# Will this change to a Trainium2 kernel pass its check?

The kernel runs 3 model parts in a row (whispe, codegen350, persimmon) on the 8 cores of one Trainium2 chip. It is written with Tile and Bass and kept as a source tree under src/, which a build step joins into one file. The check builds it, runs it in the instruction-level simulator with the race detector on, and compares the outputs with a reference. The source before the change passes.

## The change

~~~diff
--- a/src/persimmon/down.py
+++ b/src/persimmon/down.py
@@ -1,20 +1,27 @@
 from src.common.dims import COLS, P
+from src.common.pipe import Pipe
+from src.common.planner import ACT, DVE, PE
 from src.persimmon.config import HT, IN
 BANKS = (4, 5, 6, 7)
+NAME = "persimmon.down"
 def run(kit, n, channel):
     nc, live = kit.nc, kit.live
-    part = kit.sb("persimmon.part")
-    w = kit.stream.get(f"persimmon.down{n}").rearrange("p (k c) -> p k c", c=COLS)
-    for t in range(2):
-        ps = kit.ps("persimmon.down", BANKS, (P, COLS))
-        for m in range(HT):
-            nc.tensor.matmul(ps[:], lhsT=live.hid3[:, m, t * P : (t + 1) * P], rhs=w[:, m, :], start=m == 0, stop=m == HT - 1)
-        last = t == 1 and n == IN // COLS - 1
-        half = COLS // 2
-        if last:
-            nc.vector.tensor_copy(part[:, t, :half], ps[:, :half])
-            nc.scalar.copy(part[:, t, half:], ps[:, half:])
-        else:
-            (nc.scalar.copy if t else nc.vector.tensor_copy)(part[:, t, :], ps[:])
+    part, slot = kit.sb("persimmon.part"), kit.stream.get(f"persimmon.down{n}")
+    w = slot.rearrange("p (k c) -> p k c", c=COLS)
+    work = [(t, engine, cols, kit.ps("persimmon.down", BANKS, (P, COLS))) for t in range(2) for engine, cols in shares(n, t)]
+    with Pipe(kit, f"{NAME}{n % 2}", (PE, ACT, DVE)) as pipe:
+        for t, engine, cols, ps in work:
+            out = ps[:, : cols.stop - cols.start]
+            for m in range(HT):
+                lhs, last = live.hid3[:, m, t * P : (t + 1) * P], m == HT - 1
+                call = lambda: nc.tensor.matmul(out, lhsT=lhs, rhs=w[:, m, cols], start=m == 0, stop=last)
+                mark = pipe.run(PE, call, [live.hid3, slot, ps], [], last)
+            copy = nc.scalar.copy if engine is ACT else nc.vector.tensor_copy
+            pipe.run(engine, lambda: copy(part[:, t, cols], out), [ps, part], [mark])
     return channel.swap(live.got3[n][:], part[:], "R (S p) t c -> S (R p) t c")
+def shares(n, t):
+    half = COLS // 2
+    if (n, t) == (IN // COLS - 1, 1):
+        return [(DVE, slice(0, half)), (ACT, slice(half, COLS))]
+    return [(ACT if t else DVE, slice(0, COLS))]
 
--- a/src/persimmon/finish.py
+++ b/src/persimmon/finish.py
@@ -1,6 +1,6 @@
 from src.common.dims import COLS, CORES, HALF, OWN, P
 from src.persimmon.config import IN
-BANK = 0
+BANKS = (0, 2)
 def buffers(kit):
     live = kit.live
     live.y2, live.y2all = kit.sb("y2"), kit.sb("y2all")
@@ -8,17 +8,18 @@
     return [t[:] for t in (*live.got3, live.y2all)]
 def run(kit, n):
     nc, live = kit.nc, kit.live
+    half, k = COLS // 2, 2 * OWN + 1
     if n == 0:
-        live.sum3 = kit.ps("persimmon.sum", [BANK], (P, COLS))
+        live.sum3 = [kit.ps("persimmon.sum", [b], (P, half)) for b in BANKS]
     rows, own = slice(n * OWN, (n + 1) * OWN), slice(OWN, 2 * OWN)
-    ps = live.sum3[rows, :]
-    k = 2 * OWN + 1
-    nc.tensor.matmul(ps, lhsT=kit.consts.pick2[:k, own], rhs=live.y1[:k, n * COLS : (n + 1) * COLS], start=True, stop=False)
-    for t in range(2):
-        nc.tensor.matmul(ps, lhsT=kit.consts.fold[:, t * OWN : (t + 1) * OWN], rhs=live.got3[n][:, t, :], start=False, stop=t == 1)
-    half = COLS // 2
-    nc.vector.tensor_copy(live.y2[rows, :half], ps[:, :half])
-    nc.scalar.copy(live.y2[rows, half:], ps[:, half:])
+    for h, ps in enumerate(live.sum3):
+        cols = slice(h * half, (h + 1) * half)
+        rhs = live.y1[:k, n * COLS + h * half : n * COLS + (h + 1) * half]
+        nc.tensor.matmul(ps[rows, :], lhsT=kit.consts.pick2[:k, own], rhs=rhs, start=True, stop=False)
+        for t in range(2):
+            fold = kit.consts.fold[:, t * OWN : (t + 1) * OWN]
+            nc.tensor.matmul(ps[rows, :], lhsT=fold, rhs=live.got3[n][:, t, cols], start=False, stop=t == 1)
+        (nc.scalar.copy if h else nc.vector.tensor_copy)(live.y2[rows, cols], ps[rows, :])
 def store(kit, n, channel):
     nc, live = kit.nc, kit.live
     rows = slice(n * OWN, (n + 1) * OWN)
--- a/src/persimmon/flow.py
+++ b/src/persimmon/flow.py
@@ -4,10 +4,9 @@
 from src.common.dims import COLS
 from src.common.exchange import Channel
 from src.persimmon import down, enter, finish, up
-from src.persimmon.config import HT, IN
+from src.persimmon.config import IN
 from src.whispe import finish as finish1
 LAST_WAIT = 8
-EARLY = 1
 SUMS = (4, 5)
 LAG = 2
 def run(kit):
@@ -20,10 +19,8 @@
         finish2.send(kit, FIRST, channel)
         finish1.store(kit)
         finish2.store(kit, FIRST)
-        for m in range(HT):
-            up.run(kit, m)
-            if m == EARLY:
-                rows2(kit)
+        up.run(kit)
+        rows2(kit)
         kit.arena.stage("persimmon.down")
         for n in range(chunks):
             down.run(kit, n, channel)
--- a/src/persimmon/up.py
+++ b/src/persimmon/up.py
@@ -1,13 +1,26 @@
 from src.common.dims import ACTF, ALU, BLOCK, KT, P
+from src.common.pipe import Pipe
+from src.common.planner import ACT, DVE, PE
+from src.persimmon.config import HT
 BANKS = (0, 1, 2, 3)
-def run(kit, m):
+RELUS = 3
+NAME = "persimmon.up"
+def run(kit):
     nc, live = kit.nc, kit.live
-    if m == 0:
-        live.hid3 = kit.sb("persimmon.hid")
-    ps = kit.ps("persimmon.up", BANKS, (P, BLOCK))
-    for k in range(KT):
-        nc.tensor.matmul(ps[:], lhsT=live.w[:, k, m * P : (m + 1) * P], rhs=live.ng[:, k, :], start=k == 0, stop=k == KT - 1)
-    r = kit.sb("persimmon.r")
-    nc.scalar.activation(r[:], ps[:], ACTF.Relu, bias=live.bias[:, m : m + 1])
-    nc.vector.tensor_tensor(live.hid3[:, m, :], r[:], r[:], ALU.mult)
+    hid = live.hid3 = kit.sb("persimmon.hid")
+    ps = [kit.ps("persimmon.up", [b], (P, BLOCK)) for b in BANKS]
+    r = [kit.sb("persimmon.r") for _ in range(RELUS)]
+    filled, relus, squares = {}, {}, {}
+    with Pipe(kit, NAME, (PE, ACT, DVE)) as pipe:
+        for m in range(HT):
+            out, mid = ps[m % len(ps)], r[m % RELUS]
+            for k in range(KT):
+                lhs, last = live.w[:, k, m * P : (m + 1) * P], k == KT - 1
+                call = lambda: nc.tensor.matmul(out[:], lhsT=lhs, rhs=live.ng[:, k, :], start=k == 0, stop=last)
+                mark = pipe.run(PE, call, [live.w, live.ng, out], [relus[m - len(ps)]] if m >= len(ps) else [], last)
+            filled[m] = mark
+            call = lambda: nc.scalar.activation(mid[:], out[:], ACTF.Relu, bias=live.bias[:, m : m + 1])
+            relus[m] = pipe.run(ACT, call, [out, mid, live.bias], [filled[m]] + ([squares[m - RELUS]] if m >= RELUS else []))
+            call = lambda: nc.vector.tensor_tensor(hid[:, m, :], mid[:], mid[:], ALU.mult)
+            squares[m] = pipe.run(DVE, call, [mid, hid], [relus[m]])
 
~~~

## Review

The diff wraps the matmuls, copies and activations of src/persimmon/up.py and src/persimmon/down.py in a class named Pipe. This look starts from that name: where is Pipe defined, and which other files of src/ already use it or its run method?

~~~text
$ grep -rnE 'Pipe\b|pipe\.|persimmon\.(up|down|sum|hid|r|part)\b' src
src/common/pipe.py:2:class Pipe:
src/whispe/ffn.py:2:from src.common.pipe import Pipe
src/whispe/ffn.py:19:        return self.pipe.run(PE, call, tiles, needs, mark)
src/whispe/ffn.py:36:            mark = self.pipe.run(ACT, call, [ps, hid, cols], needs, m == PER - 1)
src/whispe/ffn.py:54:    pipe = Pipe(kit, NAME, (PE, ACT))
src/persimmon/down.py:6:    part = kit.sb("persimmon.part")
src/persimmon/down.py:7:    w = kit.stream.get(f"persimmon.down{n}").rearrange("p (k c) -> p k c", c=COLS)
src/persimmon/down.py:9:        ps = kit.ps("persimmon.down", BANKS, (P, COLS))
src/persimmon/config.py:13:    out = [Load(f"persimmon.up{u}", "codegen350.run", [up[:, h + PAIR * u : h + PAIR * (u + 1), :] for h in (0, half)]) for u in range(half // PAIR)]
src/persimmon/config.py:14:    return out + [Load(f"persimmon.down{n}", "persimmon.down", [down[:, :, n * COLS : (n + 1) * COLS]]) for n in range(IN // COLS)]
src/persimmon/flow.py:14:    kit.arena.stage("persimmon.up")
src/persimmon/flow.py:27:        kit.arena.stage("persimmon.down")
src/persimmon/merge.py:7:    slot = kit.stream.get(f"persimmon.up{k // PAIR}").rearrange("p (k c) -> p k c", c=HIDDEN)
src/persimmon/plan.py:4:STAGES = ["persimmon.up", "persimmon.down"]
src/persimmon/plan.py:16:    Buf("persimmon.r", (P, BLOCK), F32, UP, UP, 3),
src/persimmon/plan.py:17:    Buf("persimmon.hid", (P, HT, BLOCK), BF16, UP, DOWN),
src/persimmon/plan.py:18:    Buf("persimmon.part", (P, 2, COLS), BF16, DOWN, DOWN, 4),
src/persimmon/up.py:6:        live.hid3 = kit.sb("persimmon.hid")
src/persimmon/up.py:7:    ps = kit.ps("persimmon.up", BANKS, (P, BLOCK))
src/persimmon/up.py:10:    r = kit.sb("persimmon.r")
src/persimmon/finish.py:12:        live.sum3 = kit.ps("persimmon.sum", [BANK], (P, COLS))
~~~

The grep showed that Pipe is defined in src/common/pipe.py line 2 and that src/whispe/ffn.py uses it with engines PE and ACT. This look follows from that definition: how does Pipe order its calls, what does the mark argument do, and which semaphores does it increment and clear?

~~~text
$ cat -n src/common/pipe.py | sed -n '1,60p'
1	from src.common.planner import ACT, DVE, PE
2	class Pipe:
3	    def __init__(self, kit, name, engines):
4	        nc = kit.nc
5	        handles = {PE: nc.tensor, ACT: nc.scalar, DVE: nc.vector}
6	        self.kit, self.name, self.engines = kit, name, {e: handles[e] for e in engines}
7	        self.sems = {e: kit.sem(f"{name}.{e}") for e in engines}
8	        self.count = dict.fromkeys(engines, 0)
9	        self.seen, self.open, self.last = {}, {e: [] for e in engines}, {}
10	    def __enter__(self):
11	        self.done = {}
12	        self.guard = self.kit.tc.tile_critical(name=self.name.replace(".", "_"), done=self.done)
13	        self.guard.__enter__()
14	        return self
15	    def __exit__(self, *error):
16	        assert error[0] or not any(self.open.values()), f"{self.name}: unmarked uses"
17	        for (engine, _), (count, tile) in self.last.items():
18	            self.done.setdefault((self.sems[engine], count), []).append(tile)
19	        for engine, count in self.count.items():
20	            self.done.setdefault((self.sems[engine], count), [])
21	        return self.guard.__exit__(*error)
22	    def run(self, engine, call, tiles, needs=(), mark=True):
23	        for other, count in needs:
24	            if self.seen.get((engine, other), 0) < count:
25	                self.engines[engine].wait_ge(self.sems[other], count)
26	                self.seen[engine, other] = count
27	        ins = call()
28	        self.open[engine] += tiles
29	        if not mark:
30	            return None
31	        ins.then_inc(self.sems[engine], 1)
32	        self.count[engine] += 1
33	        for tile in self.open[engine]:
34	            self.last[engine, id(tile)] = (self.count[engine], tile[:])
35	        self.open[engine] = []
36	        return engine, self.count[engine]
~~~

The same grep showed src/whispe/ffn.py as the user of Pipe at lines 19, 36 and 54, so it is the tree's model for tiles, needs and marks. How does that file list its tiles and needs, and which semaphore name and count limits does it rely on?

~~~text
$ cat -n src/whispe/ffn.py | sed -n '1,75p'
1	from src.common.dims import ACTF, COLS, KT, P, WIDTH
2	from src.common.pipe import Pipe
3	from src.common.planner import ACT, PE
4	from src.whispe.config import CHUNK, CHUNKS, ROWS
5	UP, DOWN = (3, 4, 5), (6, 7)
6	PER = CHUNK // P
7	ORDER = [k for half in zip(range(KT // 2), range(KT // 2, KT)) for k in half]
8	NAME = "whispe.ffn"
9	class Mlp:
10	    def __init__(self, kit, pipe):
11	        self.kit, self.pipe, live = kit, pipe, kit.live
12	        self.ps = [kit.ps("whispe.up", [b], (P, PER, ROWS)) for b in UP]
13	        self.hid = [kit.sb("whispe.hid") for _ in UP]
14	        live.down = [kit.ps("whispe.down", [b], (ROWS, COLS)) for b in DOWN]
15	        self.filled, self.gelus, self.downs = {}, {}, {}
16	        self.consts = [kit.consts.tile, kit.consts.eye_tile]
17	    def matmul(self, out, lhs, rhs, tiles, start, stop, needs=(), mark=False):
18	        call = lambda: self.kit.nc.tensor.matmul(out, lhsT=lhs, rhs=rhs, start=start, stop=stop, skip_group_check=True)
19	        return self.pipe.run(PE, call, tiles, needs, mark)
20	    def up(self, c):
21	        slot, ps, h2 = self.kit.stream.get(f"whispe.up{c}"), self.ps[c % len(UP)], self.kit.live.h2
22	        w = slot.rearrange("p (k c) -> p k c", c=CHUNK)
23	        needs = [self.gelus[c - len(UP)]] if c >= len(UP) else []
24	        for m in range(PER):
25	            for n, k in enumerate(ORDER):
26	                last = m == PER - 1 and n == KT - 1
27	                lhs = w[:, k, m * P : (m + 1) * P]
28	                mark = self.matmul(ps[:, m, :], lhs, h2[:, k, :], [slot, ps, h2], n == 0, n == KT - 1, needs, last)
29	        self.filled[c] = mark
30	    def gelu(self, c):
31	        ps, hid, cols = self.ps[c % len(UP)], self.hid[c % len(UP)], self.kit.vecs.tile("whispe_b_up")
32	        needs = [self.filled[c]] + ([self.downs[c - len(UP)]] if c >= len(UP) else [])
33	        for m in range(PER):
34	            bias = self.kit.vecs.col("whispe_b_up", c * PER + m)
35	            call = lambda: self.kit.nc.scalar.activation(hid[:, m, :], ps[:, m, :], ACTF.Gelu_apprx_tanh, bias=bias)
36	            mark = self.pipe.run(ACT, call, [ps, hid, cols], needs, m == PER - 1)
37	        self.gelus[c] = mark
38	    def residual(self):
39	        live, consts = self.kit.live, self.kit.consts
40	        for n, ps in enumerate(live.down):
41	            cols = slice(n * COLS, (n + 1) * COLS)
42	            self.matmul(ps[:], consts.pick3[: ROWS + 1, :], live.hi[: ROWS + 1, cols], [ps, live.hi] + self.consts, True, False)
43	            self.matmul(ps[:], consts.eye[:ROWS, :ROWS], live.lo[:, cols], [ps, live.lo], False, False, mark=True)
44	    def down(self, c):
45	        slot, hid = self.kit.stream.get(f"whispe.down{c}"), self.hid[c % len(UP)]
46	        w = slot.rearrange("p (k c) -> p k c", c=WIDTH)
47	        for n, ps in enumerate(self.kit.live.down):
48	            for m in range(PER):
49	                end = m == PER - 1
50	                rhs = w[:, m, n * COLS : (n + 1) * COLS]
51	                mark = self.matmul(ps[:], hid[:, m, :], rhs, [slot, hid, ps], False, end and c == CHUNKS - 1, [self.gelus[c]], end)
52	        self.downs[c] = mark
53	def run(kit):
54	    pipe = Pipe(kit, NAME, (PE, ACT))
55	    mlp = Mlp(kit, pipe)
56	    with pipe:
57	        for c in range(CHUNKS + 1):
58	            if c < CHUNKS:
59	                mlp.up(c)
60	                mlp.gelu(c)
61	            if c == 0:
62	                mlp.residual()
63	            else:
64	                mlp.down(c - 1)
~~~

pipe.py lines 7 to 8 fetch each semaphore through kit.sem by name while the Python count restarts at zero, and lines 25 and 31 wait and increment on it. ffn.py makes one Pipe, whereas the changed down.py reuses two names by n % 2. Hazards so far: stale semaphore counts, PSUM banks 0, 2, 4 and 5 shared, and lost waits. Where are semaphores made and cleared?

~~~text
$ grep -rnE 'def (sem|sb|ps|get|stage|take|swap)\b|\.sem\(|sem_clear|clear|tile_critical|alloc_semaphore|release' src
src/common/kit.py:11:    def sem(self, name):
src/common/kit.py:13:            self.sems[name] = self.tc.alloc_semaphore(name.replace(".", "_"))
src/common/kit.py:15:    def sb(self, name):
src/common/kit.py:17:    def ps(self, name, banks, shape, **kw):
src/common/arena.py:49:    def stage(self, name):
src/common/arena.py:52:    def take(self, name):
src/common/pipe.py:7:        self.sems = {e: kit.sem(f"{name}.{e}") for e in engines}
src/common/pipe.py:12:        self.guard = self.kit.tc.tile_critical(name=self.name.replace(".", "_"), done=self.done)
src/common/stream.py:19:        self.sems = [kit.tc.alloc_semaphore(f"stream{i}") for i in range(SEMS)]
src/common/stream.py:23:        with self.kit.tc.tile_critical(name="fetch", done={(sem, TICKS * len(pairs)): [tile[:]]}) as section:
src/common/stream.py:45:    def get(self, name):
src/common/exchange.py:21:    def swap(self, dst, src, pattern, **sizes):
~~~

The second part of the question is how Tile treats a section opened by tile_critical with a done map, as pipe.py line 12 does. Which lines of the library define that section and its entry and exit waits?

~~~text
$ grep -rnE 'tile_critical|done\b.*=|critical' lib/concourse
(library or docs, not printed)
~~~

The library grep pointed to lib/concourse/tile_rust.pyi, which holds the semaphore allocation text and the tile_critical signature. The src grep showed kit.sem at src/common/kit.py line 11 with no clear matched in src/. How does a section with a done map order its body at entry, at exit, and on a reused semaphore?

~~~text
$ cat -n lib/concourse/tile_rust.pyi | sed -n '845,915p'
(library or docs, not printed)
~~~

The src grep pointed to src/common/kit.py lines 11 to 17 for sem, sb and ps. Does kit.sem return one handle per name without clearing it, and how does kit.ps place a tile in the listed banks and order it after the former tenant?

~~~text
$ cat -n src/common/kit.py | sed -n '1,50p'
1	from types import SimpleNamespace
2	from src.common.arena import Arena
3	from src.common.stream import Stream
4	class Kit:
5	    def __init__(self, tc, ins, outs, bufs, stages, loads):
6	        self.tc, self.nc, self.ins, self.outs = tc, tc.nc, ins, outs
7	        self.arena = Arena(tc, bufs, stages)
8	        self.stream = Stream(self, loads)
9	        self.live = SimpleNamespace()
10	        self.sems = {}
11	    def sem(self, name):
12	        if name not in self.sems:
13	            self.sems[name] = self.tc.alloc_semaphore(name.replace(".", "_"))
14	        return self.sems[name]
15	    def sb(self, name):
16	        return self.arena.take(name)
17	    def ps(self, name, banks, shape, **kw):
18	        return self.arena.turn_of(name, banks, shape, **kw)
~~~

kit.py lines 11 to 14 keep one handle per name and never clear it, so down.py's two names may be met with old counts once n reaches 2; pipe.py counts from one again. The signature lines did not show entry, exit or reuse rules. What do the docs pages say of done maps, entry waits and repeated semaphores?

~~~text
$ grep -rnE 'done=|done map|`done`|tile_critical|alloc_semaphore|critical section' docs
(library or docs, not printed)
~~~

kit.py lines 15 to 18 hand sb and ps to Arena.take and Arena.turn_of; the earlier grep put take at src/common/arena.py line 52. How are banks and SBUF slots turned over, and are tiles of an earlier tenant released before the next allocation in all of the banks the diff names, 0 to 7?

~~~text
$ cat -n src/common/arena.py | sed -n '1,80p'
1	from dataclasses import dataclass
2	from math import prod
3	from src.common.dims import BANK, BF16, F32
4	LIMIT = 207 * 1024
5	@dataclass(frozen=True)
6	class Buf:
7	    name: str
8	    shape: tuple
9	    dtype: object
10	    first: str
11	    last: str
12	    count: int = 1
13	    @property
14	    def bytes(self):
15	        size = prod(self.shape[1:]) * (2 if self.dtype is BF16 else 4)
16	        return -(-size // 32) * 32
17	def plan(bufs, stages):
18	    at = {s: i for i, s in enumerate(stages)}
19	    slots = [(b, i) for b in bufs for i in range(b.count)]
20	    slots.sort(key=lambda x: (-(at[x[0].last] - at[x[0].first] + 1) * x[0].bytes, x[0].name, x[1]))
21	    placed, out = [], {}
22	    for b, i in slots:
23	        lo, hi = at[b.first], at[b.last]
24	        assert lo <= hi, b
25	        taken = sorted((o, o + n) for o, n, l, h in placed if l <= hi and lo <= h)
26	        off = 0
27	        for s, e in taken:
28	            if off + b.bytes <= s:
29	                break
30	            off = max(off, e)
31	        placed.append((off, b.bytes, lo, hi))
32	        out[b.name, i] = off
33	    top = max(o + n for o, n, _, _ in placed)
34	    assert top <= LIMIT, f"the plan needs {top} bytes per partition"
35	    return out
36	class Arena:
37	    def __init__(self, tc, bufs, stages):
38	        self.bufs = {b.name: b for b in bufs}
39	        assert len(self.bufs) == len(bufs)
40	        self.offsets = plan(bufs, stages)
41	        self.at = {s: i for i, s in enumerate(stages)}
42	        self.now = 0
43	        self.turn = {}
44	        self.tc = tc
45	    def open(self, stack):
46	        self.sbuf = stack.enter_context(self.tc.sbuf_pool(name="arena", bufs=1))
47	        self.psum = stack.enter_context(self.tc.psum_pool(name="banks", bufs=1))
48	        return self
49	    def stage(self, name):
50	        assert self.at[name] >= self.now
51	        self.now = self.at[name]
52	    def take(self, name):
53	        b = self.bufs[name]
54	        assert self.at[b.first] <= self.now <= self.at[b.last], f"{name} is not planned for stage {self.now}"
55	        n = self.turn[name] = self.turn.get(name, -1) + 1
56	        return self.sbuf.tile(list(b.shape), b.dtype, name=f"{name}_{n}".replace(".", "_"), offset=self.offsets[name, n % b.count])
57	    def bank(self, name, index, shape, dtype=F32):
58	        n = self.turn[name] = self.turn.get(name, -1) + 1
59	        return self.psum.tile(list(shape), dtype, name=f"{name}_{n}".replace(".", "_"), offset=index * BANK)
60	    def turn_of(self, name, banks, shape, dtype=F32):
61	        n = self.turn.get(name, -1) + 1
62	        return self.bank(name, banks[n % len(banks)], shape, dtype)
~~~

The docs grep pointed to docs/trainium-docs/programming-models/02-tile.md lines 135 to 173, which say that done values are counted from a section's entry and that sections may share a semaphore. arena.py lines 52 to 62 turn slots by name and place tiles at fixed offsets. Which conditions bind entry waits, listed tiles and reuse of a semaphore by the sections of down.py?

~~~text
$ cat -n docs/trainium-docs/programming-models/02-tile.md | sed -n '116,176p'
(library or docs, not printed)
~~~

Whether banks 0, 2, 4 and 5 clash depends on the order of up, rows2, down and finish in src/persimmon/flow.py, where the diff moves rows2 behind the whole of up, with SUMS at (4, 5) and LAG at 2. What is the traced order there, and which sums and sends lie between the first and the last use of sum3 in banks 0 and 2?

~~~text
$ cat -n src/persimmon/flow.py | sed -n '1,70p'
1	from src.codegen350 import finish as finish2
2	from src.codegen350.flow_dims import FIRST, LAST
3	from src.common import warm
4	from src.common.dims import COLS
5	from src.common.exchange import Channel
6	from src.persimmon import down, enter, finish, up
7	from src.persimmon.config import HT, IN
8	from src.whispe import finish as finish1
9	LAST_WAIT = 8
10	EARLY = 1
11	SUMS = (4, 5)
12	LAG = 2
13	def run(kit):
14	    kit.arena.stage("persimmon.up")
15	    chunks = IN // COLS
16	    outs = finish1.buffers(kit) + finish2.buffers(kit) + finish.buffers(kit)
17	    with Channel(kit, outs, 2 * chunks + 3) as channel:
18	        enter.turn(kit)
19	        finish1.send(kit, channel, kit.live.gate3)
20	        finish2.send(kit, FIRST, channel)
21	        finish1.store(kit)
22	        finish2.store(kit, FIRST)
23	        for m in range(HT):
24	            up.run(kit, m)
25	            if m == EARLY:
26	                rows2(kit)
27	        kit.arena.stage("persimmon.down")
28	        for n in range(chunks):
29	            down.run(kit, n, channel)
30	            if n == chunks - 1:
31	                finish2.send(kit, LAST, channel)
32	            if n >= LAG:
33	                close(kit, n - LAG, channel)
34	        for n in range(chunks - LAG, chunks):
35	            if n == chunks - 1:
36	                warm.matmuls(kit, 1, LAST_WAIT)
37	                finish2.store(kit, LAST)
38	            close(kit, n, channel)
39	def rows2(kit):
40	    for n in range(2):
41	        finish2.run(kit, LAST, n, ("codegen350.sum", SUMS))
42	    for n in range(2):
43	        finish2.keep(kit, LAST, n)
44	def close(kit, n, channel):
45	    finish.run(kit, n)
46	    finish.store(kit, n, channel)
~~~

Lines 153, 157 and 160 of 02-tile.md say that Tile orders a body instruction after earlier work on the tensors it touches, offsets the body's waits on a listed semaphore by its count at entry, and keeps the drains if, among other cases, done= omits a tensor that the context writes. flow.py line 36 still calls warm.matmuls(kit, 1, LAST_WAIT) while sum3 is live. Are live.w, live.ng and live.bias whole tiles, and which bank do warm and the other kit.ps users take?

~~~text
$ grep -rnE 'live\.(w|ng|bias)\b.*=|def matmuls|warm\.matmuls|kit\.ps\(|arena\.bank\(|arena\.turn_of\(' src
src/common/flip.py:6:        ps = kit.ps(name, [b], (P, half, n), dtype=BF16)
src/common/warm.py:2:def matmuls(kit, bank, count):
src/common/warm.py:3:    ps = kit.ps("warm", [bank], (P, COLS))
src/common/kit.py:18:        return self.arena.turn_of(name, banks, shape, **kw)
src/common/vecs.py:21:        ps = self.kit.ps("vecs.turn", [bank], (P, P), dtype=BF16)
src/common/heads.py:36:        ps = self.ps[c] = kit.ps(a.name + ".scores", a.scores, (P, COLS))
src/common/heads.py:51:        self.ps["row"] = self.kit.ps(self.a.name + ".row", [self.a.row], (P, BLOCK))
src/common/heads.py:59:        ps = self.ps["keys", pair] = kit.ps(a.name + ".keys", a.keys, (P, 2, BLOCK))
src/common/heads.py:98:        self.mixed, self.rows = self.kit.ps(self.a.name + ".mixed", [self.a.mixed], (P, STEPS, 2, PITCH)), self.kit.sb(self.a.name + ".rows")
src/common/heads.py:106:        self.turned = self.kit.ps(self.a.name + ".keys", self.a.keys, (P, STEPS, P), dtype=BF16)
src/whispe/flow.py:19:    warm.matmuls(kit, 5, WAIT)
src/whispe/flow.py:20:    out_proj.run(kit, lambda: warm.matmuls(kit, 5, NORM))
src/whispe/flow.py:21:    warm.matmuls(kit, 5, FLIPPED)
src/whispe/flow.py:34:    warm.matmuls(kit, 7, HANDOVER)
src/whispe/norm_a.py:46:            self.ps = [self.kit.ps("whispe.turn", [b], (P, 4, BLOCK), dtype=BF16) for b in BANKS[self.j % 2]]
src/whispe/ffn.py:12:        self.ps = [kit.ps("whispe.up", [b], (P, PER, ROWS)) for b in UP]
src/whispe/ffn.py:14:        live.down = [kit.ps("whispe.down", [b], (ROWS, COLS)) for b in DOWN]
src/whispe/out_proj.py:23:    live.out = [kit.ps("whispe.o", [b], (ROWS, COLS)) for b in OUT]
src/whispe/qkv.py:11:    def matmuls(self, parts):
src/whispe/qkv.py:15:            self.ps = self.kit.ps("whispe.scores", SHAPE.scores, (P, 2, HEAD) if self.i == V else (P, n))
src/persimmon/down.py:9:        ps = kit.ps("persimmon.down", BANKS, (P, COLS))
src/persimmon/flow.py:36:                warm.matmuls(kit, 1, LAST_WAIT)
src/persimmon/merge.py:12:        self.w = kit.live.w = kit.sb("persimmon.w")
src/persimmon/merge.py:21:            self.ps = self.kit.ps("persimmon.bias", [BANK], (P, HT))
src/persimmon/merge.py:26:        self.kit.live.bias = self.kit.sb("persimmon.bias")
src/persimmon/enter.py:38:    live.ng = kit.sb("persimmon.h")
src/persimmon/enter.py:40:        ps = kit.ps("persimmon.turn", [bank], (P, HALF, BLOCK), dtype=BF16)
src/persimmon/up.py:7:    ps = kit.ps("persimmon.up", BANKS, (P, BLOCK))
src/persimmon/up.py:9:        nc.tensor.matmul(ps[:], lhsT=live.w[:, k, m * P : (m + 1) * P], rhs=live.ng[:, k, :], start=k == 0, stop=k == KT - 1)
src/persimmon/finish.py:12:        live.sum3 = kit.ps("persimmon.sum", [BANK], (P, COLS))
src/codegen350/down.py:12:    def matmuls(self, t, n):
src/codegen350/down.py:17:        ps = self.ps[t, n] = kit.ps(*RINGS[n], (P, COLS))
src/codegen350/angles.py:13:        ps = kit.ps("codegen350.turn", banks[:1], (N, TOKENS), dtype=BF16)
src/codegen350/angles.py:17:        wide = kit.ps("codegen350.spread", banks[1:], (P, TOKENS))
src/codegen350/enter.py:27:        self.ps[b] = kit.ps(*RINGS[b % 2], (P, 2, TOKENS), dtype=BF16)
src/codegen350/up.py:8:    def matmuls(self, m, part):
src/codegen350/up.py:12:            self.ps[b] = kit.ps("codegen350.up", [BANKS[b]], (P, 2, BLOCK))
src/codegen350/finish.py:7:    ps = kit.ps(*ring, (ROWS, COLS))
src/codegen350/qkv.py:14:    def matmuls(self, part):
src/codegen350/qkv.py:16:            self.ps = self.kit.ps("codegen350.scores", self.shape.scores, (P, self.n))
(43 lines in all)
~~~

merge.py lines 12 and 26 and enter.py line 38 show live.w, live.bias and live.ng as whole tiles, and flow.py line 36 hands warm.py bank 1, which differs from 0 and 2. The grep listed 40 of 43 lines, so three were not seen. The bodies of stream.get and of codegen350's finish were not opened either. Will the check confirm that ordering, counts and banks hold?

## Verdict

1. The change puts up.py and down.py into Pipe sections, moves rows2 behind up, and splits sum3 over banks 0 and 2. Before, Tile ordered these accesses itself.

2. Order inside up: PE waits for relus[m-4] on four banks, ACT for filled[m] and squares[m-3] on three r tiles, DVE for relus[m]. plan.py line 16 gives persimmon.r three slots. In down each share has its own PSUM tile, at most three over four banks, and the copy waits for the PE mark.

3. Section edges: pipe.py lines 17 to 20 list each tile under the last count of each engine that used it. By 02-tile.md line 153, Tile orders a body instruction after earlier work on the tensors it touches, and orders later code that depends on how the body used a listed tile after that tile's value. merge.py 12 and 26 and enter.py 38 show whole tiles; hid3, part and PSUM tiles are listed too.

4. Reused semaphores weigh most: kit.py 11 to 14 return the same handle for n and n + 2, while pipe.py 8 restarts at zero. By 02-tile.md 157, Tile raises the body's own waits on a listed semaphore by its count at entry, and holds an increment back while the earlier section on that semaphore is short of its full count. Line 168 asks that each listed tile be finished at its value, that the body add exactly its largest listed value on every path and that no other code use the semaphore; by line 174, increments from other cores are not held back in this way and have to be ordered with a handshake in the body. pipe.py 19 and 20 list each engine's final count. This closes it.

5. Banks: warm takes bank 1, rows2 takes 4 and 5 before down in trace order, as formerly. No clash with 0 and 2 was seen.

6. Open: stream.get and finish2's bodies were not read; a blocked order there is possible but unlikely. The kernel likely passes.

Forecast: passes.

## The check

~~~text
tile_stack_whispe_codegen350_persimmon.py: 46 modules, 1630 lines
Relative error of output 0 in the simulator: 3.339e-03
Relative error of output 1 in the simulator: 4.811e-03
Relative error of output 2 in the simulator: 5.610e-03
1 passed
~~~

## What the pass rests on

The check confirmed the changed kernel: 1 passed, with relative errors of 3.339e-03, 4.811e-03 and 5.610e-03. 02-tile.md line 118 says Tile adds no waits between the instructions of a section's body, so the needs lists in up.py carry the reuse of r and the banks. Which exact line now hands squares[m - RELUS] to ACT?

~~~text
$ cat -n src/persimmon/up.py | sed -n '1,30p'
1	from src.common.dims import ACTF, ALU, BLOCK, KT, P
2	from src.common.pipe import Pipe
3	from src.common.planner import ACT, DVE, PE
4	from src.persimmon.config import HT
5	BANKS = (0, 1, 2, 3)
6	RELUS = 3
7	NAME = "persimmon.up"
8	def run(kit):
9	    nc, live = kit.nc, kit.live
10	    hid = live.hid3 = kit.sb("persimmon.hid")
11	    ps = [kit.ps("persimmon.up", [b], (P, BLOCK)) for b in BANKS]
12	    r = [kit.sb("persimmon.r") for _ in range(RELUS)]
13	    filled, relus, squares = {}, {}, {}
14	    with Pipe(kit, NAME, (PE, ACT, DVE)) as pipe:
15	        for m in range(HT):
16	            out, mid = ps[m % len(ps)], r[m % RELUS]
17	            for k in range(KT):
18	                lhs, last = live.w[:, k, m * P : (m + 1) * P], k == KT - 1
19	                call = lambda: nc.tensor.matmul(out[:], lhsT=lhs, rhs=live.ng[:, k, :], start=k == 0, stop=last)
20	                mark = pipe.run(PE, call, [live.w, live.ng, out], [relus[m - len(ps)]] if m >= len(ps) else [], last)
21	            filled[m] = mark
22	            call = lambda: nc.scalar.activation(mid[:], out[:], ACTF.Relu, bias=live.bias[:, m : m + 1])
23	            relus[m] = pipe.run(ACT, call, [out, mid, live.bias], [filled[m]] + ([squares[m - RELUS]] if m >= RELUS else []))
24	            call = lambda: nc.vector.tensor_tensor(hid[:, m, :], mid[:], mid[:], ALU.mult)
25	            squares[m] = pipe.run(DVE, call, [mid, hid], [relus[m]])
~~~

The reuse of three r tiles and four banks occurs within the section just when HT is larger than three and four, and no printed line has yet given HT. Which values do HT in src/persimmon/config.py and the dimensions it is built from have?

~~~text
$ grep -rnE '^(HT|IN|HIDDEN|KT|P|COLS|PAIR|BLOCK|OWN|BANK|HT, IN|.*\bHT\b.*) *=|HT =' src
src/common/dims.py:2:P = 128
src/common/dims.py:5:BLOCK = 256
src/common/dims.py:7:OWN = 2 * HALF
src/common/dims.py:9:KT = WIDTH // P
src/common/dims.py:11:COLS = 512
src/common/dims.py:12:BANK = 2048
src/whispe/config.py:7:HIDDEN = 4096
src/persimmon/config.py:3:IN = 2048
src/persimmon/config.py:4:HIDDEN = 1024
src/persimmon/config.py:5:HT = HIDDEN // P
src/persimmon/config.py:8:PAIR = 2
src/persimmon/merge.py:4:BANK = 5
src/codegen350/down.py:30:                mm = Op(PE, pe(*[COLS] * (HT + 1)), lambda t=t, n=n: self.matmuls(t, n), list(needs), rank, patience, POOLS[n], behind=behind)
src/codegen350/config.py:7:HIDDEN = 512
src/codegen350/config.py:8:HT = HIDDEN // P
~~~

up.py line 23 gives ACT the wait on squares[m - RELUS], and HT is HIDDEN // P, 1024 // 128 = 8, so with three r tiles the reuse occurs for m = 3 to 7. Does the check fail once ACT no longer waits for DVE to finish reading r, with everything else unchanged?

In src/persimmon/up.py line 23 the need squares[m - RELUS] makes ACT wait until DVE has read r[m % 3], at line 24, before the activation of block m overwrites it. HT is 8, so this guards m = 3 to 7. Tile adds no waits between the instructions of the section's body, and PE waits for relus, not squares, so no other line that was read orders this read before the write. Without the need, the Relu write and the DVE read of one r tile should have no order, and the race detector should report RaceCondition.

~~~diff
--- a/src/persimmon/up.py
+++ b/src/persimmon/up.py
@@ -20,7 +20,7 @@
                 mark = pipe.run(PE, call, [live.w, live.ng, out], [relus[m - len(ps)]] if m >= len(ps) else [], last)
             filled[m] = mark
             call = lambda: nc.scalar.activation(mid[:], out[:], ACTF.Relu, bias=live.bias[:, m : m + 1])
-            relus[m] = pipe.run(ACT, call, [out, mid, live.bias], [filled[m]] + ([squares[m - RELUS]] if m >= RELUS else []))
+            relus[m] = pipe.run(ACT, call, [out, mid, live.bias], [filled[m]])
             call = lambda: nc.vector.tensor_tensor(hid[:, m, :], mid[:], mid[:], ALU.mult)
             squares[m] = pipe.run(DVE, call, [mid, hid], [relus[m]])
 
~~~

The build likely succeeds and the simulator run likely ends with a RaceCondition on a persimmon_r tile between the ACT activation and the DVE tensor_tensor of three blocks earlier.

~~~text
tile_stack_whispe_codegen350_persimmon.py: 46 modules, 1630 lines
E   concourse.bass_interp.WorkerRaceCondition: Worker process crashed during simulation: 2 (exit code 1), 5 (exit code 1), 6 (exit code 1), 8 (exit code 1)
E   Worker 2 raised bass_rust.RaceCondition: Single-core race (core 1)
E   WRITE(persimmon_r_0_2189) without proper synchronization with prior op READ(persimmon_r_0_2189) which is DVE instruction #160, but this WRITE is only synchronized with DVE instructions through #159.
E   Prior Instruction I-2205 : DVE TensorTensor wait:S[DMASW0_88]>=16 out=[dt.bfloat16@persimmon_hid_0_2184_set:[[2048, 128], [1, 256]]] in=[dt.float32@persimmon_r_0_2189_set:[[256, 128], [1, 256]], dt.float32@persimmon_r_0_2189_set:[[256, 128], [1, 256]]] op=AluOpType.mult  update:S[persimmon_up_DVE]++1 layer=timed_kernel
E   Current Instruction I-2239 : ACT Activation wait:S[stream6]>=48 out=[dt.float32@persimmon_r_0_2189_set:[[256, 128], [1, 256]]] in=[dt.float32@persimmon_up_3_2188_set:[[256, 128], [1, 256]], dt.float32@persimmon_bias_1_2137_set+3:[[8, 128], [1, 1]], 1, 0] func=ActivationFunctionType.Relu  update:S[persimmon_up_ACT]++1 layer=timed_kernel
E   Prior READ AP: PhysicalAccessPattern(ap=[[256, 128], [1, 256]], offset=0, dtype=dt.float32, dynamic_ap_info=None, memref='persimmon_r_0_2189', memsetref='persimmon_r_0_2189_set', shape_register=None, bass_ap=None)
E   Current WRITE AP: PhysicalAccessPattern(ap=[[256, 128], [1, 256]], offset=0, dtype=dt.float32, dynamic_ap_info=None, memref='persimmon_r_0_2189', memsetref='persimmon_r_0_2189_set', shape_register=None, bass_ap=None)
E   Shadow view of prior READ:1659
E   Shadow view of current WRITE:1659
E   Prior Instruction Traceback:
E     File "test_sim_stack_whispe_codegen350_persimmon.py", line 1161, in test_tile_stack_whispe_codegen350_persimmon
E       _rtest()
E     File "test_sim_stack_whispe_codegen350_persimmon.py", line 867, in test_tile_stack_whispe_codegen350_persimmon
E       _ret = tile_stack_whispe_codegen350_persimmon_kernel(tc, ins, outs)
E     File "src/main.py:8, in tile_stack_whispe_codegen350_persimmon_kernel
E       schedule__run(tc, ins, outs)
E     File "src/schedule.py:30, in schedule__run
E       schedule__everything(kit)
E     File "src/schedule.py:40, in schedule__everything
E       persimmon_flow__run(kit)
E     File "src/persimmon/flow.py:22, in persimmon_flow__run
E       persimmon_up__run(kit)
E     File "src/persimmon/up.py:25, in persimmon_up__run
E       squares[m] = pipe.run(common_planner__DVE, call, [mid, hid], [relus[m]])
E     File "src/common/pipe.py:27, in run
E       ins = call()
E     File "src/persimmon/up.py:24, in <lambda>
E       call = lambda: nc.vector.tensor_tensor(hid[:, m, :], mid[:], mid[:], common_dims__ALU.mult)
E   Current Instruction Traceback:
E     File "test_sim_stack_whispe_codegen350_persimmon.py", line 1161, in test_tile_stack_whispe_codegen350_persimmon
E       _rtest()
E     File "test_sim_stack_whispe_codegen350_persimmon.py", line 867, in test_tile_stack_whispe_codegen350_persimmon
E       _ret = tile_stack_whispe_codegen350_persimmon_kernel(tc, ins, outs)
E     File "src/main.py:8, in tile_stack_whispe_codegen350_persimmon_kernel
E       schedule__run(tc, ins, outs)
E     File "src/schedule.py:30, in schedule__run
E       schedule__everything(kit)
E     File "src/schedule.py:40, in schedule__everything
E       persimmon_flow__run(kit)
E     File "src/persimmon/flow.py:22, in persimmon_flow__run
...
E     File "src/persimmon/up.py:22, in <lambda>
E       call = lambda: nc.scalar.activation(mid[:], out[:], common_dims__ACTF.Relu, bias=live.bias[:, m : m + 1])
E   caused by RuntimeError: in instruction I-2239: OpDebugInfo(OpDebugInfoData { op_name: None, tensorizer_id: None, filename: Some("tile_stack_whispe_codegen350_persimmon.py"), lineno: Some(1119), bass_funcname: Some("persimmon_up__run.<locals>.<lambda>"), kernel_name: Some("test_tile_stack_whispe_codegen350_persimmon:timed_kernel"), 
E   (The other workers' errors are in this exception's `raised`, and on stderr.)
1 failed
~~~

## Why

In src/persimmon/up.py eight blocks share three persimmon.r tiles, and from block 3 on the need squares[m - RELUS] on line 23 makes ACT wait on DVE's semaphore, persimmon_up_DVE, before the Relu overwrites a tile. The changed kernel passed. With just that need removed, worker 2 raised RaceCondition: the Relu write to persimmon_r_0, with bias column 3, was synchronized only with DVE instructions through 159, while the earlier read was DVE instruction 160. The runs do not isolate the other needs, the done map of src/common/pipe.py, the semaphores that src/persimmon/down.py names by n % 2, or banks 0 and 2 in src/persimmon/finish.py.

To carry away: with three r tiles serving eight blocks, the kernel held where each Relu overwrite was ordered after the earlier square's read, and failed when the section lacked that wait.

Read before the verdict: src/common/pipe.py:1-60, src/whispe/ffn.py:1-75, lib/concourse/tile_rust.pyi:845-915, src/common/kit.py:1-50, src/common/arena.py:1-80, docs/trainium-docs/programming-models/02-tile.md:116-176, src/persimmon/flow.py:1-70.
